# Will this change to a Trainium2 kernel pass its check?

The kernel runs 3 model parts in a row (dcn, ernie, nllbd) on the 8 cores of one Trainium2 chip. It is written with Tile and Bass and kept as a source tree under src/, which a build step joins into one file. The check builds it, runs it in the instruction-level simulator with the race detector on, and compares the outputs with a reference. The source before the change passes.

## The change

~~~diff
--- a/src/common/stream.py
+++ b/src/common/stream.py
@@ -1,4 +1,4 @@
-RING = 6
+RING = 8
 class Stream:
     def __init__(self, k):
         self.k, self.ring, self.sent = k, [k.line(f"load{i}") for i in range(RING)], 0
--- a/src/dcn/load.py
+++ b/src/dcn/load.py
@@ -2,14 +2,18 @@
 from concourse import mybir
 from src.common.arena import BF
 from src.dcn.config import HALF, PAIR_ROWS
+PART = 256
 def parity(pid):
     return pid % 2
 def weights(k, pid):
     par = parity(pid)
     def halves(name, key, n, cols=slice(None)):
-        t, w = k[name], k.ins[key]
-        source = lambda first: w[bass.ds(first, n), cols].rearrange("(k p) m -> p k m", p=128)
-        return t, [(t[:, : n // 128, :], source(par * n)), (t[:, n // 128 :, :], source(n - par * n))]
+        t, w, parts = k[name], k.ins[key], []
+        for i, first in enumerate((par * n, n - par * n)):
+            for j in range(0, n, PART):
+                out = t[:, (i * n + j) // 128 : (i * n + j + PART) // 128, :]
+                parts.append((out, w[bass.ds(first + j, PART), cols].rearrange("(k p) m -> p k m", p=128)))
+        return t, parts
     return [
         halves("w_c0", "dcn_w_c0", 512),
         halves("w_d1a", "dcn_w_d1", 512, slice(0, 512)),
@@ -19,17 +23,17 @@
         halves("w_d2", "dcn_w_d2", 1024),
         halves("w_d3", "dcn_w_d3", 512),
     ]
-def fetch(k, ranks):
+def fetch(k, rank):
     tiles = (k["xrows0"], k["xrows1"])
     lines = [k.line(f"positions{i}") for i in range(2)]
     with k.section("fetch positions") as s:
         for i, (count, first) in enumerate(PAIR_ROWS):
             t, at = (tiles[0], 64 * i) if i < 2 else (tiles[1], 0)
-            for half, (queue, rank) in enumerate(((k.sp, ranks[0]), (k.act, ranks[1]))):
+            for half in range(2):
                 par, pair = parity(rank), rank // 2
                 out = t[at : at + count, half * HALF : half * HALF + HALF]
                 source = k.ins["dcn_x"][bass.ds(pair * count + first, count), bass.ds(HALF - par * HALF if half else par * HALF, HALF)]
-                mark = lines[i // 2].mark(queue.dma_start(out, source), 16)
+                mark = lines[i // 2].mark(k.sp.dma_start(out, source), 16)
             if i:
                 s.done(mark, t)
 def bias_sum(k):
--- a/src/schedule.py
+++ b/src/schedule.py
@@ -25,8 +25,8 @@
     table1, end = columns.plan(end, "v1", "start", "end")
     return Kernel(tc, ins, outs, Arena(tc, [dcn_plan.plan(), ernie_plan.plan(), nllbd_plan.plan(), constants, table, table1], STAGES, TOTAL))
 def begin(k, stream):
-    load.fetch(k, (stream.rank, k.act.partition_id()))
     columns.fetch(k, "v0", [f"dcn_{n}" for n in COLUMNS] + ["ernie_g_a", "ernie_g_m"], k.act)
+    load.fetch(k, stream.rank)
     consts.build(k)
     load.turn(k)
     columns.turn(k, "v0", k.bank(0))
~~~

## Review

The diff raises RING from 6 to 8 in src/common/stream.py, splits the weight transfers into parts of 256 rows in src/dcn/load.py, and moves the position fetch onto one queue. How does Stream use RING, its lines and the count of sent transfers, and on which engine?

~~~text
$ cat -n src/common/stream.py | sed -n '1,60p'
1	RING = 6
2	class Stream:
3	    def __init__(self, k):
4	        self.k, self.ring, self.sent = k, [k.line(f"load{i}") for i in range(RING)], 0
5	        self.rank = k.sp.partition_id()
6	    def put(self, s, loads):
7	        landed, inflight = [], {}
8	        for tensor, parts in loads:
9	            landed.append([])
10	            for dst, src in parts:
11	                line = self.ring[self.sent % RING]
12	                if line.name in inflight:
13	                    s.wait(self.k.sp, inflight[line.name])
14	                mark = inflight[line.name] = line.mark(self.k.sp.dma_start(dst, src), 16)
15	                s.done(mark, tensor)
16	                landed[-1].append(mark)
17	                self.sent += 1
18	        return landed
19	    def issue(self, name, loads):
20	        with self.k.section(name, "stream") as s:
21	            self.put(s, loads)
~~~

Stream.put picks line sent % RING on k.sp, waits only when that line is in inflight, a dictionary local to the call, and returns one list of marks per tensor; line 5 also reads the rank. Following put and landed from lines 6 to 18: who calls put, issue, weights and fetch, and who reads the returned marks or the rank?

~~~text
$ grep -rnE '\.put\(|\.issue\(|landed|load\.|weights\(|Stream\(|RING|stream\.rank|inflight|\.line\(' src
src/ernie/attend_a.py:4:def weights(k, w):
src/ernie/tables.py:3:    rows, line = k["turn_rows"], k.line("fetch_tables")
src/ernie/tables.py:6:            landed = line.mark(queue.dma_start(rows[:, i, :, :], k.ins[key].rearrange("(j p) e -> p j e", p=128)), 16)
src/ernie/tables.py:7:        s.done(landed, rows)
src/ernie/plan.py:3:def weights():
src/ernie/plan.py:106:    return weights() | wave_a() | wave_b()
src/nllbd/memory.py:6:    line = k.line("fetch_memory")
src/schedule.py:28:    load.fetch(k, (stream.rank, k.act.partition_id()))
src/schedule.py:31:    load.turn(k)
src/schedule.py:33:    load.bias_sum(k)
src/schedule.py:37:    stream.issue("ernie", weights.attention(k))
src/schedule.py:40:    stream.issue("memory", [nllbd_weights.loads(k, "n_c", NLLB_CHUNKS["n_c"])] + weights.others(k))
src/schedule.py:42:    stream.issue("nllbd", chunks("n_qkv", "n_o", "n_co", "n_up", "n_down"))
src/schedule.py:57:    own_tokens(k, stream.rank, A)
src/schedule.py:63:        attend_a.weights(k, A)
src/schedule.py:137:        stream = Stream(k)
src/schedule.py:145:        pieces = wave_b.pieces(k, stream.rank)
src/dcn/layers.py:10:        f.ready.update(zip(STREAMED, stream.put(s, load.weights(k, stream.rank))))
src/dcn/load.py:7:def weights(k, pid):
src/dcn/load.py:24:    lines = [k.line(f"positions{i}") for i in range(2)]
src/common/stream.py:1:RING = 6
src/common/stream.py:4:        self.k, self.ring, self.sent = k, [k.line(f"load{i}") for i in range(RING)], 0
src/common/stream.py:7:        landed, inflight = [], {}
src/common/stream.py:9:            landed.append([])
src/common/stream.py:11:                line = self.ring[self.sent % RING]
src/common/stream.py:12:                if line.name in inflight:
src/common/stream.py:13:                    s.wait(self.k.sp, inflight[line.name])
src/common/stream.py:14:                mark = inflight[line.name] = line.mark(self.k.sp.dma_start(dst, src), 16)
src/common/stream.py:16:                landed[-1].append(mark)
src/common/stream.py:18:        return landed
src/common/stream.py:21:            self.put(s, loads)
src/common/columns.py:9:    line = k.line(f"fetch_{table}")
src/common/pairs.py:6:        self.line = {name: k.line(f"arrive_{name}") for name in names}
src/common/pairs.py:7:        self.sent = k.line("sent")
src/common/kernel.py:13:            self.line_sets[chain] = {e: self.line(f"{chain}_{e}") for e in ENGINES}
~~~

The callers are line 10 of src/dcn/layers.py for the weights and lines 37, 40 and 42 of src/schedule.py for other streams; load.fetch stands at line 28. The marks go from layers.py into f.ready under STREAMED. Following that name: how does src/dcn/layers.py wait on those marks, and does any reader index a tensor's parts as two halves?

~~~text
$ cat -n src/dcn/layers.py | sed -n '1,70p'
1	from src.common.arena import F32
2	from src.common.views import flat
3	from src.dcn import cross, deep, load, norm, output
4	from src.dcn.flow import Flow
5	from src.dcn.plan import hidden
6	STREAMED = ("w_c0", "w_d1a", "w_c1", "w_d1b", "w_c2", "w_d2", "w_d3")
7	def run(k, stream):
8	    with k.section("dcn", reads=["v0_cols", "mean512", "eps5"]) as s:
9	        f = Flow(k, s)
10	        f.ready.update(zip(STREAMED, stream.put(s, load.weights(k, stream.rank))))
11	        x0 = [("x0", k["x0_own"]), ("x0", k["x0_oth"])]
12	        b_d1, b_d2, last = k.column["dcn_b_d1"], k.column["dcn_b_d2"], hidden(k["last_own"])
13	        def hidden_layer(part, bias, banks):
14	            own, oth = k[f"h{part}_own"], k[f"h{part}_oth"]
15	            mark = deep.deep(f, f"w_d{part}", x0, bias, own, banks)
16	            f.ready[f"h{part}_own"] = [mark]
17	            f.post(f"h{part}_oth", flat(oth), flat(own), mark)
18	        cross.cross(f, 0, (0, 1))
19	        hidden_layer("1a", b_d1[:, 0:4], (2, 3))
20	        cross.cross(f, 1, (0, 1))
21	        hidden_layer("1b", b_d1[:, 4:8], (4, 5))
22	        cross.cross(f, 2, (0, 1))
23	        acts = [(f"h{part}_{who}", k[f"h{part}_{who}"]) for who in ("own", "oth") for part in ("1a", "1b")]
24	        deep.deep(f, "w_d2", acts, b_d2, last, (2, 3), (0,))
25	        norm.means(f, 6)
26	        f.ready["h2"] = [deep.deep(f, "w_d2", acts, b_d2, last, (2, 3), (1,))]
27	        written = norm.squares(f, 7)
28	        f.post("last_oth", k["last_oth"][:, :].bitcast(F32), k["last_own"][:, :].bitcast(F32), f.ready["h2"][0], written)
29	        norm.join(f)
30	        output.last_layer(f, (0, 1))
31	        read = f.messages.send_all(s)
32	        for name in ("xb1", "xb2", "h1a_own", "h1b_own", "last_own"):
33	            s.done(read, k[name])
34	        s.done(f.free[0], *(k.bank(b) for b in range(8)))
~~~

These lines show no indexing of parts: line 10 stores each mark list in f.ready, and lines 15, 24 and 26 pass weight names to deep.deep, while no wait is printed. The name Flow comes from src/dcn/flow.py at line 4. How does Flow consume f.ready: by position, by last mark, or by all marks of a list?

~~~text
$ cat -n src/dcn/flow.py | sed -n '1,60p'
1	from src.common.pairs import Messages
2	from src.dcn.config import MESSAGES
3	class Flow:
4	    def __init__(self, k, s):
5	        self.k, self.s, self.nc = k, s, k.nc
6	        self.ready, self.free = {}, {}
7	        self.messages = Messages(k, MESSAGES)
8	    def wait(self, engine, *names):
9	        for name in names:
10	            for mark in self.ready.get(name, ()):
11	                self.s.wait(engine, mark)
12	    def claim(self, bank):
13	        if bank in self.free:
14	            self.s.wait(self.k.pe, self.free[bank])
15	        return self.k.bank(bank)
16	    def post(self, name, dst, src, *marks):
17	        self.ready[name] = [self.messages.post(name, dst, src, *marks)]
~~~

Flow.wait at lines 8 to 11 waits for each mark of a list, so more parts per tensor leave no part out there; whether readers call it is still to be read. Open hazards: two extra lines against a semaphore limit, s.done with many marks per tensor, reused lines across put calls, and tile slots. The line grep pointed to src/common/kernel.py line 13. How are line, mark, done and wait made?

~~~text
$ cat -n src/common/kernel.py | sed -n '1,80p'
1	from src.common.order import ENGINES, Line, Section
2	class Kernel:
3	    def __init__(self, tc, ins, outs, arena):
4	        self.tc, self.nc, self.ins, self.outs, self.arena = tc, tc.nc, ins, outs, arena
5	        nc = tc.nc
6	        self.pe, self.act, self.dve, self.pool, self.sp = nc.tensor, nc.scalar, nc.vector, nc.gpsimd, nc.sync
7	        self.every_line, self.line_sets, self.column, self.column_bf = [], {}, {}, {}
8	    def line(self, name):
9	        self.every_line.append(Line(self.tc, name))
10	        return self.every_line[-1]
11	    def section(self, name, chain="main", reads=()):
12	        if chain not in self.line_sets:
13	            self.line_sets[chain] = {e: self.line(f"{chain}_{e}") for e in ENGINES}
14	        return Section(self, name, self.line_sets[chain], reads)
15	    def bank(self, i):
16	        return self.arena.bank(i)
17	    def __getitem__(self, name):
18	        return self.arena[name]
~~~

Kernel.line adds a Line per call and section lines are shared per chain; counts, clears and done are not printed here. Line 1 imports Line and Section from src/common/order.py. How does Line count its marks, is a line ever reset, does it allot a semaphore per name, and what does Section.done do?

~~~text
$ cat -n src/common/order.py | sed -n '1,80p'
1	ENGINES = ("pe", "act", "dve", "pool", "sp")
2	class Line:
3	    def __init__(self, tc, name):
4	        self.name, self.sem, self.count = name, tc.alloc_semaphore(name), 0
5	    def mark(self, inst, by=1):
6	        inst.then_inc(self.sem, by)
7	        self.count += by
8	        return self, self.count
9	class Section:
10	    def __init__(self, k, name, lines, reads):
11	        self.k, self.name, self.lines, self.reads = k, name, lines, reads
12	        self.listed, self.waited = {}, {}
13	        for engine in ENGINES:
14	            setattr(self, engine.upper(), lines[engine])
15	    def __enter__(self):
16	        assert not any(line.count for line in self.k.every_line), "sections do not nest"
17	        self.critical = self.k.tc.tile_critical(name=self.name, done=self.listed)
18	        self.critical.__enter__()
19	        return self
20	    def wait(self, engine, mark):
21	        line, value = mark
22	        if self.waited.get((id(engine), line.name), 0) < value:
23	            self.waited[id(engine), line.name] = value
24	            engine.wait_ge(line.sem, value)
25	    def done(self, mark, *tensors):
26	        line, value = mark
27	        whole = [getattr(t, "tensor", t).ap() for t in tensors]
28	        self.listed.setdefault((line.sem, value), []).extend(whole)
29	    def __exit__(self, *failure):
30	        for line in self.k.every_line:
31	            if line.count:
32	                self.listed.setdefault((line.sem, line.count), []).extend((self.k[t] if isinstance(t, str) else t).ap() for t in self.reads)
33	                line.count = 0
34	        return self.critical.__exit__(*failure)
~~~

Each Line takes its own semaphore from tc.alloc_semaphore, marks are cumulative within a section, counts return to 0 at exit, and done lists tensors under the pair of semaphore and value for tile_critical. Its treatment of those pairs stays open. For memory, the diff's tiles w_c0 and xrows0 lead to the src.dcn.plan import of layers.py line 5: which shapes and stages has plan.py for them?

~~~text
$ cat -n src/dcn/plan.py | sed -n '1,60p'
1	from src.common.arena import BF, F32, KB, blocks
2	WEIGHTS, WORK, ROWS = 0, 94 * KB, 198 * KB
3	STATE = [128, 4, 256]
4	def hidden(last):
5	    return last[:, :1024].rearrange("p (c t) -> p c t", c=4)
6	def stats(last):
7	    return last[:, 1024:].bitcast(F32).rearrange("p (s t) -> p s t", s=2)
8	def plan():
9	    weight = lambda name, n=8: (name, "dcn", "dcn", [128, n, 512], BF)
10	    return blocks(
11	        (WEIGHTS, *map(weight, ("w_c0", "w_d1a", "w_c1", "w_c2", "w_d1b", "w_d3")), weight("w_d2", 16)),
12	        (
13	            WORK,
14	            *((f"x0_{who}", "start", "dcn", STATE, BF) for who in ("own", "oth")),
15	            *((f"h{x}_{who}", "dcn", "dcn", STATE, BF) for x in ("1a", "1b") for who in ("own", "oth")),
16	            *((f"last_{who}", "dcn", "dcn", [128, 2048], BF) for who in ("own", "oth")),
17	            *((f"xb{i}", "dcn", "dcn", STATE, BF) for i in (1, 2, 3)),
18	            *((f"xo{i}", "dcn", "dcn", STATE, BF) for i in (1, 2)),
19	            *((name, "dcn", "dcn", STATE, F32) for name in ("xf0", "xf1", "tmp")),
20	            ("sq", "dcn", "dcn", STATE, BF),
21	            ("rstd0", "dcn", "dcn", [128, 256], F32),
22	            ("bias_sum", "start", "dcn", [128, 4], F32),
23	        ),
24	        (WORK + 12 * KB, ("xrows0", "start", "start", [128, 1024], BF), ("xrows1", "start", "start", [128, 1024], BF)),
25	        (
26	            ROWS,
27	            ("yE", "dcn", "a_qkv", [128, 4, 64], BF),
28	            ("yA", "dcn", "a_qkv", [128, 4, 64], BF),
29	            ("yB", "dcn", "a_qkv", [128, 4, 128], BF),
30	            ("rowsEA", "a_qkv", "a_attn", [64, 2, 512], BF),
31	            ("rowsB", "a_qkv", "a_attn", [128, 512], BF),
32	        ),
33	    )
~~~

Six weights of shape [128, 8, 512] and one of [128, 16, 512] in BF from offset 0 keep their stages and places; 512 rows per half fill 4 slabs and 1024 fill 8, so layout stays. From order.py lines 4 and 17: where does lib define tile_critical, semaphore allocation and register allocation, which 8 lines and 32 dynamic sources may strain?

~~~text
$ grep -rnE 'def (tile_critical|alloc_semaphore|alloc_register|_?alloc_reg\w*|free_register|partition_id|_?lower_\w*ap\w*|.*critical.*)\(|(out of|not enough|No free|too many|Too many|exhaust).*(sem|reg)|NUM_SEM|MAX_SEM|num_semaphores' lib/concourse
(library or docs, not printed)
~~~

The result named lib/concourse/tile_rust.pyi, line 734 for alloc_semaphore and line 849 for tile_critical, and bacc.py lines 48 to 68 for shortages; it showed no limit for this kernel. How does tile_critical treat done pairs, several marks for one tensor, and a semaphore reused by a later section?

~~~text
$ cat -n lib/concourse/tile_rust.pyi | sed -n '845,924p'
(library or docs, not printed)
~~~

The stub gives the signature of tile_critical with the done dictionary but not its rules, so that hazard stays open. The next hazard is a reader of weights that lost its wait. From f.ready in flow.py lines 8 to 11 and the w_d2 name in layers.py: which lines in src/dcn wait for weights or read them, and which read positions or xrows?

~~~text
$ grep -rnE 'wait\(|ready|xrows|w_[cd]|section\(|dma_start|\.sp\b|k\[name\]|weight|matmul|MESSAGES|PAIR_ROWS|HALF' src/dcn
src/dcn/layers.py:6:STREAMED = ("w_c0", "w_d1a", "w_c1", "w_d1b", "w_c2", "w_d2", "w_d3")
src/dcn/layers.py:8:    with k.section("dcn", reads=["v0_cols", "mean512", "eps5"]) as s:
src/dcn/layers.py:10:        f.ready.update(zip(STREAMED, stream.put(s, load.weights(k, stream.rank))))
src/dcn/layers.py:15:            mark = deep.deep(f, f"w_d{part}", x0, bias, own, banks)
src/dcn/layers.py:16:            f.ready[f"h{part}_own"] = [mark]
src/dcn/layers.py:24:        deep.deep(f, "w_d2", acts, b_d2, last, (2, 3), (0,))
src/dcn/layers.py:26:        f.ready["h2"] = [deep.deep(f, "w_d2", acts, b_d2, last, (2, 3), (1,))]
src/dcn/layers.py:28:        f.post("last_oth", k["last_oth"][:, :].bitcast(F32), k["last_own"][:, :].bitcast(F32), f.ready["h2"][0], written)
src/dcn/layers.py:33:            s.done(read, k[name])
src/dcn/norm.py:11:    f.wait(k.pe, "xb3")
src/dcn/norm.py:13:    s.wait(k.dve, averaged)
src/dcn/norm.py:16:    s.wait(k.dve, mean)
src/dcn/norm.py:17:    f.wait(k.dve, "x")
src/dcn/norm.py:21:        s.wait(k.act, sub)
src/dcn/norm.py:23:    f.ready["sq"], f.ready["centred"] = [squared], [sub]
src/dcn/norm.py:30:    f.wait(k.pe, "sq")
src/dcn/norm.py:32:    s.wait(k.dve, summed)
src/dcn/norm.py:35:    f.wait(k.dve, "sq", "centred")
src/dcn/norm.py:38:    f.ready["scaled"] = [scaled]
src/dcn/norm.py:45:    f.wait(k.dve, "last_oth", "scaled")
src/dcn/norm.py:48:    s.wait(k.dve, both)
src/dcn/norm.py:50:    s.wait(k.dve, d)
src/dcn/norm.py:52:    s.wait(k.dve, sq)
src/dcn/norm.py:54:    s.wait(k.act, var)
src/dcn/norm.py:56:    s.wait(k.act, ln)
src/dcn/norm.py:63:        s.wait(k.dve, shifted)
src/dcn/norm.py:65:        s.wait(k.dve, moved)
src/dcn/norm.py:67:            s.wait(k.dve, r)
src/dcn/norm.py:69:        f.ready["normed " + name] = [scaled]
src/dcn/cross.py:7:    f.wait(k.pe, *ahead, own[0])
src/dcn/cross.py:10:            nc.tensor.matmul(out[c], lhsT=w[:, kk, c * 128 : c * 128 + 128], rhs=own[1][:, kk, :], start=kk == 0 and c % 2 == 0, stop=False)
src/dcn/cross.py:11:    f.wait(k.pe, oth[0])
src/dcn/cross.py:15:            mm = nc.tensor.matmul(out[c], lhsT=w[:, 4 + kk, c * 128 : c * 128 + 128], rhs=oth[1][:, kk, :], start=False, stop=kk == 3 and c % 2 == 1)
src/dcn/cross.py:21:    w, b, x0 = k[f"w_c{layer}"], k.column[f"dcn_b_c{layer}"], k["x0_own"]
src/dcn/cross.py:25:    marks = product(f, w, own, oth, banks, (f"w_c{layer}",))
src/dcn/cross.py:26:    f.wait(k.dve, "x")
src/dcn/cross.py:27:    for half, ready in enumerate(marks):
src/dcn/cross.py:29:        s.wait(k.dve, ready)
src/dcn/cross.py:34:        s.wait(k.dve, read)
src/dcn/cross.py:36:    f.ready[f"xb{layer + 1}"] = [sent]
(108 lines in all)
~~~

In cross.py, product is given w_c{layer} at line 25 and line 7 waits on pe for ahead before line 10 reads w; the list was cut at 40 lines and showed no line of deep.py or of xrows. From the w_d1 and w_d2 calls of layers.py lines 15, 24 and 26, and the name w_d3 in its line 6: does deep.py, or output.py, wait for each weight before its matmul?

~~~text
$ grep -rnE 'def (product|deep|last_layer)|product\(|f\"?w_d|w_d3|deep\(f.*:|wait\(k\.pe|f\.wait\(|k\[name\]|k\[weight' src/dcn
src/dcn/layers.py:6:STREAMED = ("w_c0", "w_d1a", "w_c1", "w_d1b", "w_c2", "w_d2", "w_d3")
src/dcn/layers.py:15:            mark = deep.deep(f, f"w_d{part}", x0, bias, own, banks)
src/dcn/layers.py:33:            s.done(read, k[name])
src/dcn/norm.py:11:    f.wait(k.pe, "xb3")
src/dcn/norm.py:17:    f.wait(k.dve, "x")
src/dcn/norm.py:30:    f.wait(k.pe, "sq")
src/dcn/norm.py:35:    f.wait(k.dve, "sq", "centred")
src/dcn/norm.py:45:    f.wait(k.dve, "last_oth", "scaled")
src/dcn/cross.py:4:def product(f, w, own, oth, banks, ahead=()):
src/dcn/cross.py:7:    f.wait(k.pe, *ahead, own[0])
src/dcn/cross.py:11:    f.wait(k.pe, oth[0])
src/dcn/cross.py:25:    marks = product(f, w, own, oth, banks, (f"w_c{layer}",))
src/dcn/cross.py:26:    f.wait(k.dve, "x")
src/dcn/config.py:7:SPEC = {f"dcn_{n}": (("hbm",) if n[0] in "bg" else (None, "hbm")) for n in COLUMNS + ["w_c0", "w_c1", "w_c2", "w_d1", "w_d2", "w_d3"]}
src/dcn/output.py:7:def last_layer(f, banks):
src/dcn/output.py:9:    marks = product(f, k["w_d3"], ("h2", hidden(k["last_own"])), ("last_oth", hidden(k["last_oth"])), banks, ("w_d3",))
src/dcn/output.py:12:        f.wait(k.dve, "normed " + name)
src/dcn/output.py:16:            added = s.DVE.mark(nc.vector.scalar_tensor_tensor(k[name][:, c, :], source, bias[:, c : c + 1], x[:, c, ts], ADD, ADD))
src/dcn/output.py:17:        s.done(added, k[name])
src/dcn/output.py:20:    s.done(marks[1], k["w_d3"], k["last_own"], k["last_oth"])
src/dcn/output.py:29:                t = nc.tensor.transpose(out[:n, c * 128 : c * 128 + 128], k[name][:, c, :], k["ident"][:, :])
src/dcn/output.py:35:            s.done(turned, k[name])
src/dcn/plain.py:49:        w, b = p.weight(pool, "dcn_w_d3"), row("dcn_b_n", "dcn_b_d3")
src/dcn/plan.py:11:        (WEIGHTS, *map(weight, ("w_c0", "w_d1a", "w_c1", "w_c2", "w_d1b", "w_d3")), weight("w_d2", 16)),
src/dcn/deep.py:3:def deep(f, weight, acts, bias, out, banks, halves=(0, 1)):
src/dcn/deep.py:4:    k, nc, s, w = f.k, f.nc, f.s, f.k[weight]
src/dcn/deep.py:7:        f.wait(k.pe, weight)
src/dcn/deep.py:9:            f.wait(k.pe, name)
src/dcn/load.py:10:        t, w = k[name], k.ins[key]
src/dcn/load.py:20:        halves("w_d3", "dcn_w_d3", 512),
~~~

deep.py line 7 waits on pe for weight, and output.py line 9 passes w_d3 to product, whose line 7 in cross.py waits for ahead. Still open from order.py lines 17 to 33: the done pairs, and counts that restart at 0 for the ring of eight. What does docs say of done values, semaphore resets and tensors listed under several semaphores?

~~~text
$ grep -rnE 'done=|`done`|tile_critical.*sem|[Cc]ritical.*(clear|reset|semaphore)|semaphores? .*(limit|256|per core)|alloc_semaphore' docs
(library or docs, not printed)
~~~

The docs line 147 of 02-tile.md says of done= that a tile listed under several keys is finished once all of them are reached, and that the count behind a listed value starts afresh at each section's entry, which lets sections share a semaphore; 00-overview.md line 102 gives 256 semaphores per core. The total that this kernel uses was not read. What does the check show for the changed kernel?

## Verdict

1. The change gives the ring 8 lines, splits weight transfers into parts of 256 rows, and moves the position transfers from two queues to k.sp, after columns.fetch.
2. Readers: flow.py lines 8 to 11 wait for each mark of a list, not for two. layers.py line 10 stores whole lists; cross.py lines 7 and 25, deep.py line 7 and output.py line 9 wait by weight name on pe. Closed.
3. Layout: a part puts first + j at slab (i*n + j)/128, as before. plan.py lines 9 to 11 give 8 slabs, 16 for w_d2, which 2 halves of 512 or 1024 rows fill. The plan is unchanged. Closed.
4. Counts: stream.py lines 11 to 14 make k.sp wait for a line's earlier mark in one put before its next transfer, for any RING. Closed within a put. Across puts, order.py line 32 lists final counts and 02-tile.md line 147 lets sections share a semaphore; likely safe, though Tile's code was not read.
5. Positions: the diff lists the last, cumulative mark of each line, so its value covers each transfer on it and one queue loses nothing. load.turn was not read; weighed as open but unlikely.
6. Limits: two more semaphores and more dynamic sources on k.sp could be refused. Totals were not read, so this is the risk that weighs most; likely it fits. The answer is that it passes.

Forecast: passes.

## The check

~~~text
tile_stack_dcn_ernie_nllbd.py: 40 modules, 1782 lines
Relative error of output 0 in the simulator: 2.633e-03
Relative error of output 1 in the simulator: 4.263e-03
Relative error of output 2 in the simulator: 5.387e-03
1 passed
~~~

## What the pass rests on

The check passed with relative errors of 2.633e-03, 4.263e-03 and 5.387e-03. Each tensor of 512 rows per half now has four marks, so the loop over marks in flow.py lines 10 and 11 bears the change. Following cross.py line 7 from the earlier grep: what stands between that wait and the read of slabs 4 to 7 of w?

~~~text
$ cat -n src/dcn/cross.py | sed -n '1,40p'
1	from concourse import mybir
2	from src.common.views import flat
3	ADD, MUL = mybir.AluOpType.add, mybir.AluOpType.mult
4	def product(f, w, own, oth, banks, ahead=()):
5	    k, nc, s = f.k, f.nc, f.s
6	    out = [f.claim(banks[c // 2])[:, (c % 2) * 256 : (c % 2) * 256 + 256] for c in range(4)]
7	    f.wait(k.pe, *ahead, own[0])
8	    for kk in range(4):
9	        for c in range(4):
10	            nc.tensor.matmul(out[c], lhsT=w[:, kk, c * 128 : c * 128 + 128], rhs=own[1][:, kk, :], start=kk == 0 and c % 2 == 0, stop=False)
11	    f.wait(k.pe, oth[0])
12	    marks = []
13	    for c in range(4):
14	        for kk in range(4):
15	            mm = nc.tensor.matmul(out[c], lhsT=w[:, 4 + kk, c * 128 : c * 128 + 128], rhs=oth[1][:, kk, :], start=False, stop=kk == 3 and c % 2 == 1)
16	        if c % 2:
17	            marks.append(s.PE.mark(mm))
18	    return marks
19	def cross(f, layer, banks):
20	    k, nc, s = f.k, f.nc, f.s
21	    w, b, x0 = k[f"w_c{layer}"], k.column[f"dcn_b_c{layer}"], k["x0_own"]
22	    own, oth = (("x0", x0), ("x0", k["x0_oth"])) if layer == 0 else ((f"xb{layer}", k[f"xb{layer}"]), (f"xo{layer}", k[f"xo{layer}"]))
23	    old = x0 if layer == 0 else k[f"xf{(layer + 1) % 2}"]
24	    new, newb, tmp = k[f"xf{layer % 2}"], k[f"xb{layer + 1}"], k["tmp"]
25	    marks = product(f, w, own, oth, banks, (f"w_c{layer}",))
26	    f.wait(k.dve, "x")
27	    for half, ready in enumerate(marks):
28	        cs, bank = slice(2 * half, 2 * half + 2), k.bank(banks[half])
29	        s.wait(k.dve, ready)
30	        for j in range(2):
31	            c = 2 * half + j
32	            read = s.DVE.mark(nc.vector.scalar_tensor_tensor(tmp[:, c, :], bank[:, j * 256 : j * 256 + 256], b[:, c : c + 1], x0[:, c, :], ADD, MUL))
33	        f.free[banks[half]] = read
34	        s.wait(k.dve, read)
35	        sent = s.DVE.mark(nc.vector.tensor_tensor(newb[:, cs, :], tmp[:, cs, :], old[:, cs, :], ADD))
36	    f.ready[f"xb{layer + 1}"] = [sent]
37	    if layer < 2:
38	        f.post(f"xo{layer + 1}", flat(k[f"xo{layer + 1}"]), flat(newb), sent)
39	    for half in range(2):
40	        cs = slice(2 * half, 2 * half + 2)
~~~

The grep placed the wait for a deep layer's weight at line 7 of src/dcn/deep.py without the lines around it. Following that line, as the second reader of the streamed weights: which matmul follows the wait, on which slabs, and does another wait on the pe engine come between them?

~~~text
$ cat -n src/dcn/deep.py | sed -n '1,30p'
1	from concourse import mybir
2	RELU = mybir.ActivationFunctionType.Relu
3	def deep(f, weight, acts, bias, out, banks, halves=(0, 1)):
4	    k, nc, s, w = f.k, f.nc, f.s, f.k[weight]
5	    for half in halves:
6	        bank = f.claim(banks[half])
7	        f.wait(k.pe, weight)
8	        for i, (name, act) in enumerate(acts):
9	            f.wait(k.pe, name)
10	            for j in range(2):
11	                c = 2 * half + j
12	                for kk in range(4):
13	                    mm = nc.tensor.matmul(
14	                        bank[:, j * 256 : j * 256 + 256],
15	                        lhsT=w[:, 4 * i + kk, c * 128 : c * 128 + 128],
16	                        rhs=act[:, kk, :],
17	                        start=i == 0 and j == 0 and kk == 0,
18	                        stop=i == len(acts) - 1 and j == 1 and kk == 3,
19	                    )
20	        ready = s.PE.mark(mm)
21	        s.wait(k.act, ready)
22	        for j in range(2):
23	            c = 2 * half + j
24	            done = s.ACT.mark(nc.scalar.activation(out[:, c, :], bank[:, j * 256 : j * 256 + 256], RELU, bias=bias[:, c : c + 1]))
25	        f.free[banks[half]] = done
26	    s.done(ready, w, *(act for _, act in acts))
27	    s.done(done, out)
28	    return done
~~~

In cross.py no wait for a weight stands between line 7 and the read of slabs 4 to 7 at line 15; line 11 names oth[0], which is x0 for layer 0. In deep.py line 7 precedes the matmul at line 13, and line 9 names only activations. What does the check report when Flow.wait covers just the first two marks of a list?

Safety rests on Flow.wait going over every mark of a tensor, whatever their number. By the diff, w_c0 has four parts: two for slabs 0 to 3, two for slabs 4 to 7, each on its own ring line. With the first two marks alone, the wait of cross.py line 7 leaves slabs 4 to 7 uncovered, and the matmul of line 15 can read them while the transfers on load2 and load3 still write.

~~~diff
--- a/src/dcn/flow.py
+++ b/src/dcn/flow.py
@@ -7,7 +7,7 @@
         self.messages = Messages(k, MESSAGES)
     def wait(self, engine, *names):
         for name in names:
-            for mark in self.ready.get(name, ()):
+            for mark in self.ready.get(name, ())[:2]:
                 self.s.wait(engine, mark)
     def claim(self, bank):
         if bank in self.free:
~~~

The build should succeed and the run should fail: the race detector likely reports a RaceCondition between a matmul on pe and a weight transfer, likely on w_c0; otherwise the check should stop on uninitialized bytes of that tile.

~~~text
tile_stack_dcn_ernie_nllbd.py: 40 modules, 1782 lines
E   concourse.bass_interp.WorkerRaceCondition: Worker process crashed during simulation: 1 (exit code 1), 2 (exit code 1), 3 (exit code 1), 4 (exit code 1), 5 (exit code 1), 6 (exit code 1), 7 (exit code 1), 8 (exit code 1)
E   Worker 1 raised bass_rust.RaceCondition: Single-core race (core 0)
E   READ(timed_kernel/w_c0_228) without proper synchronization with prior op WRITE(timed_kernel/w_c0_228) that updates load2 to 16, but this READ only waited on load2 >= 0. The prior op is SDMA packets on HWDGE queue of SP (qSPDynamicHW) engines 0,1,2,3,4,5,6,7,8,9,10,11,12,13,14,15 (#8 on engine 0).
E   Prior Instruction I-237 :  SP DMACopy out=[dt.bfloat16@timed_kernel/w_c0_228_set+2048:[[4096, 128], [512, 2], [1, 512]], R64[SP_bcreg0_lo:SP_bcreg0_hi]] in=[dt.bfloat16@dcn_w_c0_set:R[SP_tmp_9543][[512, 128], [65536, 2], [1, 512]], R64[SP_bcreg0_lo:SP_bcreg0_hi]] queue=qSPDynamicHW mode=Copy oob_is_err=True cce_op=AluOpType.bypass single_packet=False ant_dge_precooked=True  update:S[load2]+=16 layer=timed_kernel
E   Current Instruction I-313 :  PE Matmult wait:S[main_act]>=2 out=[dt.float32@bank0_set:[[512, 128], [1, 256]]] in=[dt.bfloat16@timed_kernel/x0_oth_188_set:[[1024, 128], [1, 256]], dt.bfloat16@timed_kernel/w_c0_228_set+2048:[[4096, 128], [1, 128]]] start_tensor_calc=False stop_tensor_calc=False tile_size=(128, 128) tile_position=(0, 0)  layer=timed_kernel
E   Prior WRITE AP: PhysicalAccessPattern(ap=[[4096, 128], [512, 2], [1, 512]], offset=2048, dtype=dt.bfloat16, dynamic_ap_info=None, memref='timed_kernel/w_c0_228', memsetref='timed_kernel/w_c0_228_set', shape_register=None, bass_ap=None)
E   Current READ AP: PhysicalAccessPattern(ap=[[4096, 128], [1, 128]], offset=2048, dtype=dt.bfloat16, dynamic_ap_info=None, memref='timed_kernel/w_c0_228', memsetref='timed_kernel/w_c0_228_set', shape_register=None, bass_ap=None)
E   Shadow view of prior WRITE:24
E   Shadow view of current READ:118
E   Prior Instruction Traceback:
E     File "test_sim_stack_dcn_ernie_nllbd.py", line 1161, in test_tile_stack_dcn_ernie_nllbd
E       _rtest()
E     File "test_sim_stack_dcn_ernie_nllbd.py", line 867, in test_tile_stack_dcn_ernie_nllbd
E       _ret = tile_stack_dcn_ernie_nllbd_kernel(tc, ins, outs)
E     File "src/main.py:9, in tile_stack_dcn_ernie_nllbd_kernel
E       schedule__run(tc, ins, outs)
E     File "src/schedule.py:140, in schedule__run
E       dcn_layers__run(k, stream)
E     File "src/dcn/layers.py:10, in dcn_layers__run
E       f.ready.update(zip(dcn_layers__STREAMED, stream.put(s, dcn_load__weights(k, stream.rank))))
E     File "src/common/stream.py:14, in put
E       mark = inflight[line.name] = line.mark(self.k.sp.dma_start(dst, src), 16)
E   Current Instruction Traceback:
E     File "test_sim_stack_dcn_ernie_nllbd.py", line 1161, in test_tile_stack_dcn_ernie_nllbd
E       _rtest()
E     File "test_sim_stack_dcn_ernie_nllbd.py", line 867, in test_tile_stack_dcn_ernie_nllbd
E       _ret = tile_stack_dcn_ernie_nllbd_kernel(tc, ins, outs)
E     File "src/main.py:9, in tile_stack_dcn_ernie_nllbd_kernel
E       schedule__run(tc, ins, outs)
E     File "src/schedule.py:140, in schedule__run
E       dcn_layers__run(k, stream)
E     File "src/dcn/layers.py:18, in dcn_layers__run
E       dcn_cross__cross(f, 0, (0, 1))
E     File "src/dcn/cross.py:25, in dcn_cross__cross
E       marks = dcn_cross__product(f, w, own, oth, banks, (f"w_c{layer}",))
E     File "src/dcn/cross.py:15, in dcn_cross__product
E       mm = nc.tensor.matmul(out[c], lhsT=w[:, 4 + kk, c * 128 : c * 128 + 128], rhs=oth[1][:, kk, :], start=False, stop=kk == 3 and c % 2 == 1)
E   caused by RuntimeError: in instruction I-313: OpDebugInfo(OpDebugInfoData { op_name: None, tensorizer_id: None, filename: Some("tile_stack_dcn_ernie_nllbd.py"), lineno: Some(417), bass_funcname: Some("dcn_cross__product"), kernel_name: Some("test_tile_stack_dcn_ernie_nllbd:timed_kernel"), 
E   (The other workers' errors are in this exception's `raised`, and on stderr.)
1 failed
~~~

## Why

The changed kernel passes, and its dcn weight reads rest on a wait that takes every mark of a tensor. In src/common/stream.py, put makes one mark per transfer; src/dcn/layers.py line 10 stores each tensor's list in f.ready, and Flow.wait in src/dcn/flow.py goes through the whole list. With that loop cut to two marks, the matmul at src/dcn/cross.py line 15 read w_c0 at offset 2048, slab 4, having waited only on load2 >= 0, and the detector raised RaceCondition against the transfer that brings load2 to 16. The runs do not isolate the ring of eight, its reuse wait, or the queue and order of the position fetch. In these runs, dcn weight reads held where the wait covered all marks of the tensor, and a read of w_c0 raced where it left out the transfer writing those bytes.

Read before the verdict: src/common/stream.py:1-60, src/dcn/layers.py:1-70, src/dcn/flow.py:1-60, src/common/kernel.py:1-80, src/common/order.py:1-80, src/dcn/plan.py:1-60, lib/concourse/tile_rust.pyi:845-924.
